# Will this change to a Trainium2 kernel pass its check?

The kernel runs 3 model parts in a row (electra, cnx2, lstm) on the 8 cores of one Trainium2 chip. It is written with Tile and Bass and kept as a source tree under src/, which a build step joins into one file. The check builds it, runs it in the instruction-level simulator with the race detector on, and compares the outputs with a reference. The source before the change passes.

## The change

~~~diff
--- a/src/cnx2/conv.py
+++ b/src/cnx2/conv.py
@@ -27,6 +27,7 @@
     copied = [(act, act(nc.scalar.activation(half("c_u", 0), us[0], Act.Copy)))]
     pe.hold(nc.vector, conved[1])
     copied.append((dve, dve(nc.vector.tensor_copy(out=half("c_u", 1), in_=us[1]))))
+    spin(env, s, (1, 0), 1)
     total = s.take((2, 1))[:, PAD:PAD + OWN]
     for h in range(2):
         copied[h][0].hold(nc.tensor, copied[h][1])
--- a/src/cnx2/layer.py
+++ b/src/cnx2/layer.py
@@ -1,7 +1,6 @@
 from src.cnx2 import conv, ffn, finish, prepare, response
 from src.common.exchange import Mail
 from src.common.pe import spin
-from src.electra import leave
 def run(env, s, loads):
     h_mail, a_mail, y_mail = ([Mail(env, f"c_{n}{h}", renew=h == 1) for h in range(2)] for n in "hay")
     z_mail = Mail(env, "c_z", renew=True)
@@ -18,18 +17,15 @@
         if b == 0:
             prepare.diagonals(env, s, 1, 2, 5)
         load(h_mail[1])
-        spin(env, s, (1, 0), (13, 16)[b])
-        if b == 1:
-            s.need(env.nc.gpsimd, "c_hall1")
-            leave.share(env, s)
+        spin(env, s, (1, 0), (13, 20)[b])
         ffn.up(env, s, b)
         response.share(env, s, b, z_mail)
         ffn.down(env, s, b, 0, a_mail, {1: lambda: response.weigh(env, s)})
         ffn.down(env, s, b, 1, y_mail, {})
         finish.add(env, s)
         response.factor(env, s)
+        load(y_mail[1])
         if b == 0:
-            load(y_mail[1])
             prepare.diagonals(env, s, 1, 5, 7)
         spin(env, s, (2, 0), 4)
         finish.add_weighed(env, s, b == 1)
--- a/src/electra/ffn.py
+++ b/src/electra/ffn.py
@@ -1,7 +1,7 @@
 from concourse import mybir
 from concourse.alu_op_type import AluOpType as Op
 from src.common import tables
-from src.common.pe import transpose
+from src.common.pe import spin, transpose
 from src.electra.config import D, KEEP
 from src.electra.rows import normalize
 Act = mybir.ActivationFunctionType
@@ -17,6 +17,7 @@
         ps = s.take(bank)[:, 0:KEEP]
         dve.hold(nc.tensor, marks[k])
         m = pe(transpose(env, ps, a["e_nx"][:, 128 * k:128 * k + 128], ident[0:KEEP, 0:KEEP]))
+        spin(env, s, (3, 1), 1 if k < 3 else 3)
         if k % 2:
             pe.hold(nc.scalar, m)
             evac.append((act, act(nc.scalar.activation(a["e_nT"][:, k, :], ps, Act.Identity, bias=col[:, 4 + k:5 + k], scale=col[:, k:k + 1]))))
--- a/src/electra/leave.py
+++ b/src/electra/leave.py
@@ -1,7 +1,7 @@
 from concourse import mybir
 from concourse.alu_op_type import AluOpType as Op
 from src.common.exchange import Mail
-from src.common.pe import transpose
+from src.common.pe import spin, transpose
 from src.electra.config import A_ROWS, B_ROWS, HALO, KEEP, WIN
 Act = mybir.ActivationFunctionType
 def turn(env, s, marks):
@@ -11,6 +11,7 @@
         ps = s.take(bank)[:, 0:WIN]
         dve.hold(nc.tensor, marks[k])
         m = pe(transpose(env, ps, a["e_nx"][0:WIN, 128 * k:128 * k + 128], ident[0:WIN, 0:WIN]))
+        spin(env, s, (3, 1), 1 if k < 3 else 5)
         if k % 2:
             pe.hold(nc.scalar, m)
             s.give(bank, act, act(nc.scalar.activation(xb[:, k, :], ps, Act.Identity, bias=col[:, 12 + k:13 + k], scale=col[:, 8 + k:9 + k])))
--- a/src/lstm/layer.py
+++ b/src/lstm/layer.py
@@ -2,6 +2,7 @@
 from src.common import tables
 from src.common.exchange import Mail
 from src.common.pe import spin
+from src.electra import leave
 from src.lstm import prepare, rows
 from src.lstm.config import GROUP, SLOTS, STEPS
 from src.lstm.post import Post
@@ -61,6 +62,8 @@
         rec.bias(i + 1)
         rec.gates_x(i + 1, range(0, 8))
     rec.share(i)
+    if i == 3:
+        leave.share(env, s)
     for name in names:
         if name.split(".")[1] in SENDS and not name.endswith("share_out"):
             stage(posts, name)
--- a/src/schedule.py
+++ b/src/schedule.py
@@ -27,12 +27,11 @@
         thin = lambda queue, a, b: lloads.w_back(env, queue)[a:b]
         w0, w1 = (cloads.weights(env, b) for b in range(2))
         electra.run(env, s, cloads.small(env, 0),
-                    lambda: w0[0:1] + thin("sp", 0, 18) + w0[1:] + lloads.initial(env),
+                    lambda: w0 + thin("sp", 0, 18) + lloads.initial(env),
                     lambda i: ((lloads.state(env), cloads.small(env, 1)), (thin("pool", 18, 32),))[i])
         w_in, mlp = lloads.w_in(env), lloads.mlp(env)
         wo, up, md = mlp[0:8], mlp[8:12], mlp[12:15]
-        pauses = [w1[0:1] + w_in[0:3], w1[1:] + w_in[3:6], w_in[6:8], lloads.mlp_small(env) + wo[0:2] + up[0:1], wo[2:4] + up[1:2],
-                  wo[4:6] + up[2:3], wo[6:8] + up[3:4], md[0:1], [], md[1:2], md[2:3]]
+        pauses = [w1[0:1], w1[1:] + w_in[0:6], w_in[6:8], up + lloads.mlp_small(env), wo[0:4], wo[4:8], md[0:1], [], md[1:2], [], md[2:3]]
         cnx2.run(env, s, pauses)
         posts = lstm.run(env, s, pauses)
         banks = [b[:] for b in env.arena.banks]
~~~

## Review

Nothing has been read yet. The change moves leave.share from cnx2 to lstm, moves load(y_mail[1]) and adds spins. What order of loads and layers does src/schedule.py set before the change?

~~~text
$ cat -n src/schedule.py | sed -n '1,44p'
1	from src.cnx2 import layer as cnx2
2	from src.cnx2 import loads as cloads
3	from src.common import columns, constants, exchange
4	from src.common.lines import section
5	from src.common.map import place
6	from src.electra import layer as electra
7	from src.electra import leave
8	from src.electra import loads as eloads
9	from src.lstm import layer as lstm
10	from src.lstm import loads as lloads
11	from src.lstm import rows as lrows
12	def start(env, s):
13	    nc, groups = env.nc, env.stream.issue_groups
14	    x, small = eloads.first(env)
15	    env.stream.issue(s, x)
16	    env.read_core_index("sp")
17	    groups(s, nc.scalar, small[0:2], small[2:3], small[3:])
18	    constants.build(env, s, 3072)
19	    exchange.hello(env, s)
20	    env.read_core_index("pool")
21	    groups(s, nc.gpsimd, eloads.residual(env), eloads.rows(env), columns.loads(env, "e_stage", eloads.vectors(env)))
22	def run(env):
23	    place(env.arena)
24	    constants.identity(env)
25	    with section(env, "main") as s:
26	        start(env, s)
27	        thin = lambda queue, a, b: lloads.w_back(env, queue)[a:b]
28	        w0, w1 = (cloads.weights(env, b) for b in range(2))
29	        electra.run(env, s, cloads.small(env, 0),
30	                    lambda: w0[0:1] + thin("sp", 0, 18) + w0[1:] + lloads.initial(env),
31	                    lambda i: ((lloads.state(env), cloads.small(env, 1)), (thin("pool", 18, 32),))[i])
32	        w_in, mlp = lloads.w_in(env), lloads.mlp(env)
33	        wo, up, md = mlp[0:8], mlp[8:12], mlp[12:15]
34	        pauses = [w1[0:1] + w_in[0:3], w1[1:] + w_in[3:6], w_in[6:8], lloads.mlp_small(env) + wo[0:2] + up[0:1], wo[2:4] + up[1:2],
35	                  wo[4:6] + up[2:3], wo[6:8] + up[3:4], md[0:1], [], md[1:2], md[2:3]]
36	        cnx2.run(env, s, pauses)
37	        posts = lstm.run(env, s, pauses)
38	        banks = [b[:] for b in env.arena.banks]
39	        for line in (s.pe, s.act, s.dve):
40	            s.done(line, line.n, *banks)
41	    leave.store(env)
42	    lrows.store(env)
43	    for p in posts:
44	        p.store()
~~~

In src/cnx2/layer.py, what stands around leave.share and around load(y_mail[1])?

~~~text
$ cat -n src/cnx2/layer.py | sed -n '1,43p'
1	from src.cnx2 import conv, ffn, finish, prepare, response
2	from src.common.exchange import Mail
3	from src.common.pe import spin
4	from src.electra import leave
5	def run(env, s, loads):
6	    h_mail, a_mail, y_mail = ([Mail(env, f"c_{n}{h}", renew=h == 1) for h in range(2)] for n in "hay")
7	    z_mail = Mail(env, "c_z", renew=True)
8	    def load(mail):
9	        env.stream.issue(s, loads.pop(0), gate=(mail.sent, mail.sent.n))
10	    s.meet(env.nc.scalar, env.nc.vector)
11	    for b in range(2):
12	        conv.norm(env, s, conv.conv(env, s, b, lambda k: k % 4 if b == 0 else k))
13	        conv.share(env, s, h_mail)
14	        if b == 0:
15	            finish.enter(env, s)
16	        finish.residual(env, s, b)
17	        prepare.fold_up(env, s, b)
18	        if b == 0:
19	            prepare.diagonals(env, s, 1, 2, 5)
20	        load(h_mail[1])
21	        spin(env, s, (1, 0), (13, 16)[b])
22	        if b == 1:
23	            s.need(env.nc.gpsimd, "c_hall1")
24	            leave.share(env, s)
25	        ffn.up(env, s, b)
26	        response.share(env, s, b, z_mail)
27	        ffn.down(env, s, b, 0, a_mail, {1: lambda: response.weigh(env, s)})
28	        ffn.down(env, s, b, 1, y_mail, {})
29	        finish.add(env, s)
30	        response.factor(env, s)
31	        if b == 0:
32	            load(y_mail[1])
33	            prepare.diagonals(env, s, 1, 5, 7)
34	        spin(env, s, (2, 0), 4)
35	        finish.add_weighed(env, s, b == 1)
36	    for h in range(2):
37	        s.need(env.nc.gpsimd, f"c_y1{h}")
38	        m = h_mail[h].send(env, env.arena["y1all"][:, h, :, :], env.arena["c_y1"][:, h, :], "repeat", "R p f -> S p R f")
39	        s.note(f"y1all{h}", (h_mail[h].arrived, m))
40	        h_mail[h].close(s, [f"c_hall{h}", "y1all"], [f"c_h{h}", "c_y1"])
41	        for mail in (a_mail[h], y_mail[h]):
42	            mail.close(s, ["c_recv"], ["c_send"])
43	    z_mail.close(s, ["c_sizes"], ["c_ssq"])
~~~

In src/lstm/layer.py, at which step would the moved leave.share stand, and what consumes its result?

~~~text
$ cat -n src/lstm/layer.py | sed -n '1,80p'
1	from concourse import mybir
2	from src.common import tables
3	from src.common.exchange import Mail
4	from src.common.pe import spin
5	from src.lstm import prepare, rows
6	from src.lstm.config import GROUP, SLOTS, STEPS
7	from src.lstm.post import Post
8	from src.lstm.recur import Recurrence
9	Act = mybir.ActivationFunctionType
10	PLAN = {
11	    4: ["0.project"], 5: ["0.share_x"], 6: ["0.stats", "0.turn"], 7: ["0.up01"], 8: ["0.up2", "1.project"], 9: ["1.share_x", "0.down"],
12	    10: ["0.share_parts", "1.stats", "1.turn"], 11: ["0.total", "0.share_out", "1.up01"],
13	}
14	STORES = {8: "e_y0all", 9: "l_y1r"}
15	TAIL = ["2.project", "2.share_x", "1.up2", "1.down", "2.stats", "x 1.share_parts", "2.turn", "2.up", "2.down",
16	        "2.share_parts", "1.total", "1.share_out", "2.total", "2.share_out"]
17	SENDS = ("share_x", "share_parts", "share_out")
18	def run(env, s, loads):
19	    mails = {n: Mail(env, f"l_{n}") for n in ("x", "p0", "p1", "o0", "o1", "o2")}
20	    posts, rec = [Post(env, s, g, mails["x"], mails[f"p{g % 2}"], mails[f"o{g}"]) for g in range(3)], Recurrence(env, s)
21	    tables.warm(env, s, Act.Sigmoid)
22	    rows.gather(env, s)
23	    for i in range(STEPS):
24	        step(env, s, rec, posts, i)
25	        if loads:
26	            env.stream.issue(s, loads.pop(0), gate=(rec.mails[i % 2].sent, rec.mails[i % 2].sent.n))
27	        if i in STORES:
28	            s.done(rec.mails[i % 2].sent, rec.mails[i % 2].sent.n, STORES[i])
29	    assert not loads
30	    rec.close()
31	    rec.mails[(STEPS - 1) % 2].arrived.hold(env.nc.vector, rec.arrived[STEPS])
32	    posts[2].keep(STEPS - 1)
33	    tables.warm(env, s, Act.Sqrt)
34	    for name in TAIL:
35	        if name.startswith("x "):
36	            s.need(env.nc.gpsimd, "xall2")
37	        stage(posts, name.removeprefix("x "))
38	    return posts
39	def stage(posts, name):
40	    g, what = name.split(".")
41	    getattr(posts[int(g)], what)()
42	def step(env, s, rec, posts, i):
43	    nc, names = env.nc, PLAN.get(i, [])
44	    if i == 0:
45	        env.stream.hold(nc.tensor, "l_bin", "l_win", "l_wback")
46	        s.need(nc.tensor, "part", "l_start")
47	        rec.bias(0)
48	        rec.gates_h(0, stop=False)
49	        s.need(nc.tensor, "y1t_first0")
50	        rec.gates_x(0, (0, 1, 2, 6, 7, 8))
51	        s.need(nc.tensor, "y1t_first1")
52	        rec.ready = s.pe(rec.gates_x(0, (3, 4, 5, 9, 10, 11), stop=True))
53	        s.need(nc.tensor, "y1t")
54	    else:
55	        rec.gates_h(i)
56	        for e in (nc.vector, nc.gpsimd):
57	            rec.mails[(i - 1) % 2].arrived.hold(e, rec.arrived[i])
58	        posts[(i - 1) // GROUP].keep(i - 1)
59	    rec.cell(i)
60	    if i + 1 < STEPS:
61	        rec.bias(i + 1)
62	        rec.gates_x(i + 1, range(0, 8))
63	    rec.share(i)
64	    for name in names:
65	        if name.split(".")[1] in SENDS and not name.endswith("share_out"):
66	            stage(posts, name)
67	    if i + 1 < STEPS:
68	        rec.gates_x(i + 1, range(8, SLOTS))
69	    if i < 4:
70	        spin(env, s, (3, 1), 5)
71	    for name in names:
72	        if name.split(".")[1] not in SENDS or name.endswith("share_out"):
73	            stage(posts, name)
74	    if 4 < i < STEPS - 1:
75	        spin(env, s, (3, 1), 2)
76	    if i in (0, 1, 2):
77	        rows.turn(env, s, i)
78	    if i in (1, 2, 7):
79	        posts[{1: 0, 2: 1, 7: 2}[i]].residual()
80	    if i == 4:
~~~

Before the change src/cnx2/layer.py pops three load groups, and src/lstm/layer.py pops the rest. The change lets cnx2 pop a fourth group. How does src/common/exchange.py implement send, close and renew?

~~~text
$ cat -n src/common/exchange.py | sed -n '1,28p'
1	from src.common.lines import Line
2	ARRIVED = 16
3	class Mail:
4	    def __init__(self, env, name, renew=False):
5	        self.name, self.renew, self.outs = name, renew, []
6	        self.arrived = Line(env.tc, f"{name}_in", ARRIVED, fresh=True)
7	        env.transfers.append(self.arrived)
8	        self.own(env)
9	    def own(self, env):
10	        self.sent = Line(env.tc, f"{self.name}_out{len(self.outs) or ''}", env.nc.gpsimd.remote_dma_broadcast_local_sem_inc)
11	        self.outs.append(self.sent)
12	        env.transfers.append(self.sent)
13	    def send(self, env, dst, src, kind, pattern, **sizes):
14	        if self.renew and self.sent.n:
15	            self.own(env)
16	        env.nc.gpsimd.remote_dma_broadcast_einops(dst, src, self.arrived.sem, self.sent.sem, sizes=sizes or None, **{kind: pattern})
17	        self.arrived.n += ARRIVED
18	        self.sent.n += self.sent.step
19	        return self.arrived.n
20	    def close(self, s, dst, src):
21	        s.done(self.arrived, self.arrived.n, *dst)
22	        for sent in self.outs:
23	            s.done(sent, sent.n, *src)
24	def hello(env, s):
25	    a, mail = env.arena, Mail(env, "hello")
26	    s.need(env.nc.gpsimd, "half")
27	    mail.send(env, a["hello"][:].rearrange("p (r f) -> p r f", f=1), a["half"][0:1, 0:1], "repeat", "R p f -> S p R f")
28	    mail.close(s, ["hello"], ["half"])
~~~

Each Mail with renew has its own sent line per send. In src/common/stream.py, what does issue with a gate wait on, on which queue, and who counts?

~~~text
$ cat -n src/common/stream.py | sed -n '1,34p'
1	RING = 16
2	LOADED = 16
3	class Load:
4	    def __init__(self, name, dst, src):
5	        self.name, self.dst, self.src = name, dst, src
6	class Stream:
7	    def __init__(self, env):
8	        self.env, self.at, self.own, self.here = env, 0, 0, {}
9	        self.ring = [env.tc.alloc_semaphore(f"load{i}") for i in range(RING)]
10	    def issue(self, s, loads, gate=None):
11	        eng = self.env.nc.sync
12	        if gate and loads:
13	            gate[0].hold(eng, gate[1])
14	        for load in loads:
15	            slot, turn = self.at % RING, self.at // RING
16	            self.at += 1
17	            if turn:
18	                eng.wait_ge(self.ring[slot], LOADED * turn)
19	            self.start(s, eng, load, self.ring[slot], LOADED * (turn + 1))
20	    def issue_groups(self, s, eng, *groups):
21	        for group in groups:
22	            self.own += 1
23	            sem = self.env.tc.alloc_semaphore(f"own{self.own}")
24	            for load in group:
25	                self.start(s, eng, load, sem, LOADED * len(group))
26	    def start(self, s, eng, load, sem, count):
27	        eng.dma_start(out=load.dst, in_=load.src).then_inc(sem, LOADED)
28	        self.here.setdefault(load.name, []).append((sem, count))
29	        s.done_at.setdefault((sem, count), []).append(self.env.arena[load.name][:])
30	    def hold(self, engine, *names, first=None):
31	        for name in names:
32	            last = {sem.num: (sem, count) for sem, count in self.here[name][:first]}
33	            for sem, count in last.values():
34	                engine.wait_ge(sem, count)
~~~

How do take, give, need, note, done and hold work in src/common/lines.py?

~~~text
$ cat -n src/common/lines.py | sed -n '1,45p'
1	from contextlib import contextmanager
2	class Line:
3	    def __init__(self, tc, name, step=1, fresh=False):
4	        self.sem, self.step, self.n, self.name = tc.alloc_semaphore(name, fresh=fresh), step, 0, name
5	    def __call__(self, inst):
6	        inst.then_inc(self.sem, self.step)
7	        self.n += self.step
8	        return self.n
9	    def hold(self, engine, mark):
10	        engine.wait_ge(self.sem, mark)
11	class Section:
12	    def __init__(self, env, done):
13	        self.env, self.done_at, self.board, self.credit = env, done, {}, {}
14	        self.pe, self.act, self.dve, self.pool = env.lines
15	    def done(self, line, mark, *names):
16	        whole = [self.env.arena[n][:] if isinstance(n, str) else self.env.arena.pair_of(n) for n in names]
17	        self.done_at.setdefault((line.sem, mark), []).extend(whole)
18	    def close_lines(self):
19	        for line in (*self.env.lines, *self.env.transfers):
20	            if line.n:
21	                self.done_at.setdefault((line.sem, line.n), [])
22	    def note(self, name, *marks):
23	        self.board[name] = marks
24	    def need(self, engine, *names):
25	        for name in names:
26	            for line, mark in self.board[name]:
27	                line.hold(engine, mark)
28	    def meet(self, *engines):
29	        for engine in engines:
30	            for line in self.env.lines:
31	                line.hold(engine, line.n)
32	    def give(self, bank, line, mark):
33	        self.credit[bank] = (line, mark)
34	    def take(self, bank):
35	        if bank in self.credit:
36	            line, mark = self.credit.pop(bank)
37	            line.hold(self.env.nc.tensor, mark)
38	        return self.env.arena.banks[bank[0]][:, bank[1], :]
39	@contextmanager
40	def section(env, name):
41	    done = {}
42	    with env.tc.tile_critical(name=name, done=done):
43	        sec = Section(env, done)
44	        yield sec
45	        sec.close_lines()
~~~

Where does src/common/map.py place the tiles, and by what rule do they share bytes?

~~~text
$ cat -n src/common/map.py | sed -n '1,17p'
1	from src.cnx2 import plan as cnx2
2	from src.common import constants
3	from src.common.arena import TOTAL
4	from src.electra import plan as electra
5	from src.lstm import plan as lstm
6	def place(a):
7	    small = a.stack(0, constants.PLAN + cnx2.CONSTS + cnx2.SHARED + lstm.CONSTS)
8	    weights = a.stack(small, electra.WEIGHTS)
9	    assert a.stack(small, lstm.MLP + lstm.POST_ROWS) <= weights
10	    kept = a.stack(weights, electra.KEPT + cnx2.MAIL + cnx2.KEPT)
11	    state = a.stack(kept, lstm.STATE)
12	    bridge = a.stack(state, electra.CONSTS + electra.BRIDGE)
13	    work = max(a.stack(bridge, electra.FRONT), a.stack(bridge, electra.BACK), a.stack(state, cnx2.WORK))
14	    cweights = a.stack(work, cnx2.WEIGHTS)
15	    assert a.stack(work, lstm.POST) <= cweights
16	    end = a.stack(cweights, lstm.RECUR + lstm.STORED)
17	    assert end <= TOTAL
~~~

In src/common/pe.py, what does spin write and read, and is it counted on a semaphore?

~~~text
$ cat -n src/common/pe.py | sed -n '1,9p'
1	def zero(env, bank):
2	    a = env.arena
3	    return env.nc.tensor.matmul(bank, lhsT=a["ones"][:], rhs=a["zeros"][:], start=True, stop=True)
4	def spin(env, s, bank, n):
5	    ps = s.take(bank)
6	    for _ in range(n):
7	        zero(env, ps)
8	def transpose(env, out, src, ident):
9	    return env.nc.tensor.matmul(out, lhsT=src, rhs=ident, start=True, stop=True)
~~~

Hazards named. First, a spin can overwrite a bank still in use: (1, 0) in conv, (3, 1) between the transposes of src/electra/ffn.py and of src/electra/leave.py. Second, the gate on y_mail[1].sent. Third, the ring slots of reordered loads. Fourth, MLP loads over electra weights. Fifth, gpsimd loses its c_hall1 wait. In src/electra/ffn.py, who holds bank (3, 1) before, during and after the transposes?

~~~text
$ cat -n src/electra/ffn.py | sed -n '1,72p'
1	from concourse import mybir
2	from concourse.alu_op_type import AluOpType as Op
3	from src.common import tables
4	from src.common.pe import transpose
5	from src.electra.config import D, KEEP
6	from src.electra.rows import normalize
7	Act = mybir.ActivationFunctionType
8	HALF = D // 2
9	GROUP = 4
10	BANKS = ((3, 0), (3, 1), (1, 0), (1, 1))
11	def up(env, s, marks, beside):
12	    nc, a, ident, col, pe, act, dve = env.nc, env.arena, env.arena["ident"], env.arena["col_a"], s.pe, s.act, s.dve
13	    evac = []
14	    s.need(nc.scalar, "col_a")
15	    for k in range(4):
16	        bank = (1 + k // 2, k % 2)
17	        ps = s.take(bank)[:, 0:KEEP]
18	        dve.hold(nc.tensor, marks[k])
19	        m = pe(transpose(env, ps, a["e_nx"][:, 128 * k:128 * k + 128], ident[0:KEEP, 0:KEEP]))
20	        if k % 2:
21	            pe.hold(nc.scalar, m)
22	            evac.append((act, act(nc.scalar.activation(a["e_nT"][:, k, :], ps, Act.Identity, bias=col[:, 4 + k:5 + k], scale=col[:, k:k + 1]))))
23	        else:
24	            pe.hold(nc.vector, m)
25	            evac.append((dve, dve(nc.vector.tensor_scalar(out=a["e_nT"][:, k, :], in0=ps, scalar1=col[:, k:k + 1], scalar2=col[:, 4 + k:5 + k], op0=Op.mult, op1=Op.add))))
26	        s.give(bank, *evac[k])
27	    tables.warm(env, s, Act.Gelu_apprx_tanh)
28	    beside()
29	    for line, m in evac:
30	        line.hold(nc.tensor, m)
31	    env.stream.hold(nc.tensor, "e_brow")
32	    done = []
33	    for g in range(4):
34	        bank = s.take(BANKS[g])
35	        env.stream.hold(nc.tensor, "e_wup", first=g + 1)
36	        for i in range(GROUP):
37	            m, ps = GROUP * g + i, bank[:, 128 * i:128 * i + KEEP]
38	            nc.tensor.matmul(ps, lhsT=a["e_brow"][:, 128 * m:128 * m + 128], rhs=a["ones"][:, 0:KEEP], start=True, stop=False)
39	            for k in range(4):
40	                mm = nc.tensor.matmul(ps, lhsT=a["e_wup"][:, k, 128 * m:128 * m + 128], rhs=a["e_nT"][:, k, :], start=False, stop=k == 3)
41	        mark = pe(mm)
42	        pe.hold(nc.scalar, mark)
43	        src = bank.rearrange("p (i c) -> p i c", i=GROUP)[:, :, 0:KEEP]
44	        done.append(act(nc.scalar.activation(a["e_hid"][:, GROUP * g:GROUP * g + GROUP, :], src, Act.Gelu_apprx_tanh)))
45	        s.give(BANKS[g], act, done[g])
46	    tables.warm(env, s, Act.Sqrt)
47	    s.done(pe, pe.n, "e_wup", "e_brow", "e_nT")
48	    s.done(act, act.n, "e_nT")
49	    s.done(dve, dve.n, "e_nT")
50	    return done
51	def down(env, s, hid):
52	    nc, a, vec, pe, pool = env.nc, env.arena, env.arena["e_vec"], s.pe, s.pool
53	    parts = []
54	    for half in range(2):
55	        env.stream.hold(nc.tensor, "e_wdown", first=half + 1)
56	        ps = s.take((0, half))[0:KEEP, 0:HALF]
57	        for k in range(16):
58	            if half == 0 and k % GROUP == 0:
59	                s.act.hold(nc.tensor, hid[k // GROUP])
60	            mm = nc.tensor.matmul(ps, lhsT=a["e_hid"][:, k, :], rhs=a["e_wdown"][:, k, HALF * half:HALF * half + HALF], start=k == 0, stop=k == 15)
61	        parts.append((ps, pe(mm)))
62	    s.note("e_weights_free", (pe, pe.n))
63	    marks = normalize(env, s, parts, "e_x1")
64	    s.dve.hold(nc.gpsimd, marks[-1])
65	    m = pool(nc.gpsimd.tensor_tensor(out=a["e_y0"][:], in0=a["e_nx"][:], in1=vec[:, 4, :], op=Op.mult))
66	    pool.hold(nc.gpsimd, m)
67	    s.note("e_y0", (pool, pool(nc.gpsimd.tensor_tensor(out=a["e_y0"][:], in0=a["e_y0"][:], in1=vec[:, 5, :], op=Op.add))))
68	    s.done(pe, pe.n, "e_hid", "e_wdown")
69	    s.done(s.act, s.act.n, "e_hid", "e_mv")
70	    s.done(s.dve, s.dve.n, "e_t", "e_stats", "e_mv", "e_nx")
71	    s.done(pool, pool.n, "e_vec", "e_bias", "e_x1", "e_nx", "e_y0")
72	    return marks
~~~

In src/electra/ffn.py, up gives back each bank that it takes; down takes (0, 0) and (0, 1) and has no give in its own lines. Over the whole of src/, where are banks taken, given, spun or indexed directly?

~~~text
$ grep -rnE 'take\(|give\(|banks|spin\(|credit|bank = ' src
src/electra/layer.py:14:    spin(env, s, (2, 0), 8)
src/electra/layer.py:16:    spin(env, s, (2, 0), 6)
src/electra/layer.py:23:    spin(env, s, (2, 0), 8)
src/electra/rows.py:26:        s.give((0, h), dve, m)
src/electra/rows.py:38:        ps = s.take((0, half))[0:KEEP, 0:HALF]
src/electra/leave.py:10:        bank = (1 + k // 2, k % 2)
src/electra/leave.py:11:        ps = s.take(bank)[:, 0:WIN]
src/electra/leave.py:16:            s.give(bank, act, act(nc.scalar.activation(xb[:, k, :], ps, Act.Identity, bias=col[:, 12 + k:13 + k], scale=col[:, 8 + k:9 + k])))
src/electra/leave.py:19:            s.give(bank, dve, dve(nc.vector.tensor_scalar(out=xb[:, k, :], in0=ps, scalar1=col[:, 8 + k:9 + k], scalar2=col[:, 12 + k:13 + k], op0=Op.mult, op1=Op.add)))
src/electra/ffn.py:16:        bank = (1 + k // 2, k % 2)
src/electra/ffn.py:17:        ps = s.take(bank)[:, 0:KEEP]
src/electra/ffn.py:26:        s.give(bank, *evac[k])
src/electra/ffn.py:34:        bank = s.take(BANKS[g])
src/electra/ffn.py:45:        s.give(BANKS[g], act, done[g])
src/electra/ffn.py:56:        ps = s.take((0, half))[0:KEEP, 0:HALF]
src/electra/attend.py:20:            ps = s.take((n % 2, i))
src/electra/attend.py:25:        peaked[n] = dve(nc.vector.tensor_reduce(out=a["e_max"][:, n:n + 1], in_=a.banks[n % 2][:, :, 0:320], axis=mybir.AxisListType.XY, op=Op.max, negate=True))
src/electra/attend.py:30:        expd[n] = act(nc.scalar.activation(a["e_p"][:, n % 2, :].rearrange("p (i c) -> p i c", i=2), a.banks[n % 2][:, :, 0:320], Act.Exp,
src/electra/attend.py:33:            s.give((n % 2, i), act, expd[n])
src/electra/attend.py:40:        p, pt, bank = a["e_p"][:, n % 2, :], a["e_pT"][:, n % 2, :, :], (2, n % 2)
src/electra/attend.py:41:        ps = s.take(bank)
src/electra/attend.py:50:        s.give(bank, act, copied[n])
src/electra/attend.py:52:        pt, t, bank = a["e_pT"][:, n % 2, :, :], ORDER[n], (3, n % 2)
src/electra/attend.py:53:        mx = s.take(bank)[0:64, 0:128]
src/electra/attend.py:61:        s.give(bank, dve, kept[n])
src/electra/qkv.py:13:        bank = (t % 2, t // 2 % 2)
src/electra/qkv.py:14:        ps = s.take(bank)
src/electra/qkv.py:25:        s.give(bank, *copied[t])
src/electra/qkv.py:29:        qk, v = a.banks[2][:, t // 4, 128 * (t % 4):128 * (t % 4) + 128], a.banks[3][:, 0, 64 * t:64 * t + 64]
src/electra/qkv.py:38:        m = dve(nc.vector.tensor_scalar(out=a["e_qT"][:, cols], in0=a.banks[2][0:64, i, 0:width], scalar1=a["e_bqk32"][0:64, :], scalar2=0.125, op0=Op.add, op1=Op.mult))
src/electra/qkv.py:40:        s.give((2, i), act, act(nc.scalar.activation(a["e_kT"][:, cols], a.banks[2][64:128, i, 0:width], Act.Identity, bias=a["e_bqk32"][64:128, :])))
src/electra/qkv.py:57:    m = dve(nc.vector.tensor_copy(out=a["e_v"][:], in_=a.banks[3][:, 0, 0:320].rearrange("p (t e) -> p t e", t=TILES)))
src/electra/qkv.py:58:    s.give((3, 0), dve, m)
src/cnx2/layer.py:21:        spin(env, s, (1, 0), (13, 16)[b])
src/cnx2/layer.py:34:        spin(env, s, (2, 0), 4)
src/cnx2/response.py:26:    bank, den = s.take((0, 0))[:, PAD:PAD + 24], a["c_den"]
src/cnx2/response.py:33:    s.give((0, 0), dve, m)
src/cnx2/conv.py:13:        ps = s.take((0, h))[:, PAD:PAD + HALF]
src/cnx2/conv.py:24:    us = [a.banks[0][:, h, PAD:PAD + HALF].rearrange("p (k t) -> p k t", k=HK) for h in range(2)]
src/cnx2/conv.py:30:    total = s.take((2, 1))[:, PAD:PAD + OWN]
(98 lines in all)
~~~

In src/cnx2/ffn.py, which waits stand before each send of a_mail and y_mail, and which banks does it take?

~~~text
$ cat -n src/cnx2/ffn.py | sed -n '1,80p'
1	from concourse import mybir
2	from concourse.alu_op_type import AluOpType as Op
3	from src.cnx2.config import COL, HK, KT, MT, OWN, PAD, POS, WIN
4	from src.common.pe import zero
5	from src.common.views import windows
6	Act = mybir.ActivationFunctionType
7	UP = ((3, 0), (3, 1), (2, 1))
8	DOWN = (((0, 0), (0, 1), (1, 0), (1, 1), (2, 0), (2, 1)), ((3, 0), (3, 1), (0, 0), (0, 1), (1, 0), (1, 1)))
9	def up(env, s, b):
10	    nc, a, pe, act, dve = env.nc, env.arena, s.pe, s.act, s.dve
11	    s.need(nc.tensor, f"c_wup{b}", "ones", "zeros")
12	    for k in range(KT if b == 0 else 0):
13	        zero(env, s.take((k // 2, k % 2)))
14	    ps = [s.take(bank)[:, PAD:PAD + POS] for bank in UP]
15	    hall = [a[f"c_hall{h}"][:].rearrange("p r (k t) -> p r k t", k=HK) for h in range(2)]
16	    def part(m, h):
17	        for i in range(HK):
18	            k = HK * h + i
19	            mm = nc.tensor.matmul(ps[m].rearrange("p (r t) -> p r t", t=OWN), lhsT=a[f"c_wup{b}"][:, k, 128 * m:128 * m + 128],
20	                                  rhs=hall[h][:, :, i, :], start=k == 0, stop=k == KT - 1)
21	        return mm
22	    s.need(nc.tensor, "c_hall0")
23	    part(0, 0)
24	    part(1, 0)
25	    s.need(nc.tensor, "c_hall1")
26	    marks = [pe(part(0, 1)), pe(part(1, 1))]
27	    part(2, 0)
28	    marks.append(pe(part(2, 1)))
29	    for m in range(MT):
30	        pe.hold(nc.scalar, marks[m])
31	        g = act(nc.scalar.activation(a["c_hid"][:, m, :], ps[m], Act.Gelu_apprx_tanh, bias=a[f"c_bup{b}"][:, m:m + 1]))
32	        s.give(UP[m], act, g)
33	        s.note(f"c_hid{m}", (act, g))
34	        act.hold(nc.vector, g)
35	        q = dve(nc.vector.scalar_tensor_tensor(out=a["c_junk"][:, m, :], in0=a["c_hid"][:, m, :], scalar=1.0, in1=a["c_hid"][:, m, :], op0=Op.mult, op1=Op.mult, accum_out=a["c_ssq"][:, m:m + 1]))
36	    s.note("c_ssq", (dve, q))
37	    s.done(pe, pe.n, "c_hall0", "c_hall1", f"c_wup{b}")
38	    s.done(act, g, f"c_bup{b}")
39	    s.done(dve, dve.n, "c_junk", "c_ssq")
40	def down(env, s, b, part, mails, hooks):
41	    nc, a, pe, act, dve = env.nc, env.arena, s.pe, s.act, s.dve
42	    w, hid, ls = a[f"c_wdown{b}"], a[("c_hid", "c_hidg")[part]], a[f"c_col{b}"][:, COL["ls"]:COL["ls"] + KT]
43	    banks, ps, evac = DOWN[part], {}, []
44	    def product(k, ms):
45	        if k not in ps:
46	            ps[k] = s.take(banks[k])
47	            if banks[k][0] == 3:
48	                for edge in (slice(0, PAD), slice(PAD + POS, 2 * PAD + POS)):
49	                    nc.tensor.matmul(ps[k][:, edge], lhsT=a["ones"][:], rhs=a["zeros"][:, 0:PAD], start=True, stop=True)
50	        for m in ms:
51	            mm = nc.tensor.matmul(ps[k][:, PAD:PAD + POS], lhsT=w[:, m, 128 * k:128 * k + 128], rhs=hid[:, m, :], start=m == 0, stop=m == MT - 1)
52	        return mm
53	    if part == 0:
54	        env.stream.hold(nc.tensor, f"c_wdown{b}")
55	        for m in (0, 1):
56	            s.need(nc.tensor, f"c_hid{m}")
57	            for k in range(KT - 1):
58	                product(k, [m])
59	        s.need(nc.tensor, "c_hid2")
60	    else:
61	        s.need(nc.tensor, f"c_hidg{MT - 1}")
62	    for e in (nc.scalar, nc.vector):
63	        for mail in mails:
64	            mail.sent.hold(e, mail.sent.n)
65	    for k in range(KT):
66	        mark = pe(product(k, range(MT) if part or k == KT - 1 else [MT - 1]))
67	        src = windows(ps[k], 0, OWN, 8, WIN)
68	        dst = a["c_send"][:, 2 * part + k // HK, :, :].rearrange("p s (k t) -> p s k t", k=HK)[:, :, k % HK, :]
69	        if k % 2 == 0:
70	            pe.hold(nc.scalar, mark)
71	            evac.append((act, act(nc.scalar.activation(dst, src, Act.Copy, scale=ls[:, k:k + 1]))))
72	        else:
73	            pe.hold(nc.vector, mark)
74	            evac.append((dve, dve(nc.vector.tensor_scalar_mul(dst, src, ls[:, k:k + 1]))))
75	        s.give(banks[k], *evac[k])
76	        if k in hooks:
77	            hooks[k]()
78	        if k % HK == HK - 1:
79	            h = k // HK
80	            for line, m in evac[-2:]:
~~~

In src/cnx2, banks (1, 0) and (1, 1) go through give in ffn.down. Over src/, where do e_y0, e_y0all, c_hall1 and the y_mail lines appear, and which holds name l_wmdown?

~~~text
$ grep -rnE 'e_y0|c_hall|c_recv|l_wmdown|y1all|columns\.turn' src
src/electra/rows.py:11:    columns.turn(env, s, "e_stage", 16, (0, 1), "col_a")
src/electra/plan.py:24:KEPT = [("e_y0", (KEEP, D), BF16), ("e_y0all", (KEEP, HEADS, D), BF16)]
src/electra/leave.py:30:    a, mail = env.arena, Mail(env, "e_y0")
src/electra/leave.py:31:    s.need(env.nc.gpsimd, "e_y0")
src/electra/leave.py:32:    mail.send(env, a["e_y0all"][:], a["e_y0"][:], "repeat", "R p f -> S p R f")
src/electra/leave.py:33:    mail.close(s, ["e_y0all"], ["e_y0"])
src/electra/leave.py:36:    al = a["e_y0all"]
src/electra/ffn.py:65:    m = pool(nc.gpsimd.tensor_tensor(out=a["e_y0"][:], in0=a["e_nx"][:], in1=vec[:, 4, :], op=Op.mult))
src/electra/ffn.py:67:    s.note("e_y0", (pool, pool(nc.gpsimd.tensor_tensor(out=a["e_y0"][:], in0=a["e_y0"][:], in1=vec[:, 5, :], op=Op.add))))
src/electra/ffn.py:71:    s.done(pool, pool.n, "e_vec", "e_bias", "e_x1", "e_nx", "e_y0")
src/cnx2/layer.py:23:            s.need(env.nc.gpsimd, "c_hall1")
src/cnx2/layer.py:38:        m = h_mail[h].send(env, env.arena["y1all"][:, h, :, :], env.arena["c_y1"][:, h, :], "repeat", "R p f -> S p R f")
src/cnx2/layer.py:39:        s.note(f"y1all{h}", (h_mail[h].arrived, m))
src/cnx2/layer.py:40:        h_mail[h].close(s, [f"c_hall{h}", "y1all"], [f"c_h{h}", "c_y1"])
src/cnx2/layer.py:42:            mail.close(s, ["c_recv"], ["c_send"])
src/cnx2/plan.py:14:    ("c_send", (128, 4, 8, HK * WIN), BF16), ("c_recv", (128, 4, 8, HK * WIN), BF16), ("c_hidg", (128, MT, POS), BF16),
src/cnx2/plan.py:16:MAIL = [("c_hall0", (128, 8, HK * OWN), BF16), ("c_hall1", (128, 8, HK * OWN), BF16)]
src/cnx2/plan.py:17:KEPT = [("c_y1", (128, 2, HK * OWN), BF16), ("y1all", (128, 2, 8, HK * OWN), BF16), ("y1t", (128, KT, POS), BF16)]
src/cnx2/conv.py:68:        m = mails[h].send(env, env.arena[f"c_hall{h}"][:], env.arena[f"c_h{h}"][:], "repeat", "R p f -> S p R f")
src/cnx2/conv.py:69:        s.note(f"c_hall{h}", (mails[h].arrived, m))
src/cnx2/finish.py:20:    s.need(env.nc.tensor, f"c_recv{i}")
src/cnx2/finish.py:22:        mm = env.nc.tensor.matmul(ps, lhsT=a["ident"][:], rhs=a["c_recv"][:, i, r, :], start=r == 0, stop=r == 7)
src/cnx2/finish.py:53:    s.done(s.pe, s.pe.n, "ident", "c_recv")
src/cnx2/ffn.py:15:    hall = [a[f"c_hall{h}"][:].rearrange("p r (k t) -> p r k t", k=HK) for h in range(2)]
src/cnx2/ffn.py:22:    s.need(nc.tensor, "c_hall0")
src/cnx2/ffn.py:25:    s.need(nc.tensor, "c_hall1")
src/cnx2/ffn.py:37:    s.done(pe, pe.n, "c_hall0", "c_hall1", f"c_wup{b}")
src/cnx2/ffn.py:83:            arrived = mails[h].send(env, a["c_recv"][:, i, :, :], a["c_send"][:, i, :, :].rearrange("p s f -> p (s f)"), "rearrange", "R p (S f) -> S p R f")
src/cnx2/ffn.py:84:            s.note(f"c_recv{i}", (mails[h].arrived, arrived))
src/cnx2/prepare.py:7:    columns.turn(env, s, f"c_stage{b}", COLS, bank, f"c_col{b}", f"c_colb{b}")
src/lstm/layer.py:14:STORES = {8: "e_y0all", 9: "l_y1r"}
src/lstm/rows.py:7:    s.need(nc.vector, "y1all0")
src/lstm/rows.py:8:    s.need(nc.scalar, "y1all1")
src/lstm/rows.py:12:            src = a["y1all"][:, h, lo:hi, :].rearrange("p r (k t) -> p r k t", k=HK)
src/lstm/rows.py:20:    s.done(s.dve, s.dve.n, "y1all", "y1t")
src/lstm/rows.py:21:    s.done(s.act, s.act.n, "y1all", "y1t")
src/lstm/plan.py:4:MLP = [("l_wmup", (128, SLOTS, MID), BF16), ("l_wmdown", (128, 3, H), BF16), ("l_wo", (128, SLOTS, UNITS), BF16)]
src/lstm/prepare.py:25:    columns.turn(env, s, "l_stage", 27, (3, 1), "l_col", "l_colb")
src/lstm/post.py:127:        self.env.stream.hold(nc.tensor, "l_wmdown")
src/lstm/post.py:134:                mm = nc.tensor.matmul(ps, lhsT=a["l_hid"][:, m, :], rhs=a["l_wmdown"][:, m, 512 * n:512 * n + 512], start=m == 0, stop=m == 2)
(42 lines in all)
~~~

Outside electra, the listing shows e_y0all only at src/lstm/layer.py line 14. Two points rest on unseen lines: the middle of response.py and of post.py. Does the changed kernel pass the check?

## Verdict

1. The change adds spins, regroups the loads (some come earlier, w_in[0:3] comes later), moves leave.share from cnx2 b=1 to lstm step 3 and drops the gpsimd wait on c_hall1.
2. Spins: take (lines.py 34-38) makes PE wait for the last give. Bank (3, 1) is given by attend.py 61, then ffn.py 45; (1, 0) by leave.py 19 and cnx2/ffn.py 75. Later takes stand behind the spin on PE. Closed.
3. Gate: y_mail[1] renews its sent line per send (exchange.py 14-15), so the b=1 gate meets no later increment. Closed.
4. Memory: l_wmup, l_wmdown and l_wo overlay electra weights (map.py 8-9). The gates follow PE work later than electra's ffn.down. Closed.
5. Ring: each reuse of a slot waits for its full count (stream.py 17-18). Pauses number 11: four pops in cnx2, seven in lstm. Closed.
6. e_y0 and e_y0all have bytes of their own (map.py 10); need on e_y0 and close remain. Closed.
7. The heaviest risk is the lost c_hall1 wait. PE still waits for it (cnx2/ffn.py 25) before the results that a_mail and y_mail send. Likely harmless; the middle of response.py and of post.py was not read, so those stay open with small weight.

Forecast: passes.

## The check

~~~text
tile_stack_electra_cnx2_lstm.py: 41 modules, 1595 lines
Relative error of output 0 in the simulator: 4.167e-03
Relative error of output 1 in the simulator: 5.071e-03
Relative error of output 2 in the simulator: 5.989e-03
1 passed
~~~

## What the pass rests on

The check passed, with relative errors up to 5.989e-03. The store of e_y0all follows the share that moved to lstm step 3, and mail.close lists its arrival. What does lib/concourse/tile.py say that a done entry orders, and an entry with an empty list?

~~~text
$ grep -rnE 'done=|done\[|`done`|done:|_done' lib/concourse/tile.py
(nothing)
~~~

That pattern finds nothing in lib/concourse/tile.py, so what a done entry orders is not shown. Which lines of docs/ describe the done argument of tile_critical and its empty lists?

~~~text
$ grep -rnE 'done=|done.*(tile_critical|semaphore|empty)|tile_critical.*done' docs/trainium-docs/programming-models/02-tile.md
(library or docs, not printed)
~~~

Line 147 of docs/trainium-docs/programming-models/02-tile.md says that a tile listed in done= at more than one key counts as finished once every one of them has been reached; its example at line 140 has a key with an empty list. e_y0all is also listed through STORES. Does the store of e_y0all rest on the arrival of the moved share?

leave.share now sends at lstm step 3, and mail.close in src/electra/leave.py line 33 lists e_y0all under the arrived count 16 of the mail e_y0. The store on sync reads e_y0all after the section. Without that key the tile is finished at the step 8 count of this core's own sent line (src/lstm/layer.py lines 27 and 28), which says nothing of the bytes that the other cores write. The race detector should then likely report a RaceCondition between the store's read and a remote write to e_y0all.

~~~diff
--- a/src/electra/leave.py
+++ b/src/electra/leave.py
@@ -31,7 +31,7 @@
     a, mail = env.arena, Mail(env, "e_y0")
     s.need(env.nc.gpsimd, "e_y0")
     mail.send(env, a["e_y0all"][:], a["e_y0"][:], "repeat", "R p f -> S p R f")
-    mail.close(s, ["e_y0all"], ["e_y0"])
+    mail.close(s, [], ["e_y0"])
 def store(env):
     nc, a, y = env.nc, env.arena, env.outs[0]
     al = a["e_y0all"]
~~~

Data race: the build goes through, and the race detector stops the run with RaceCondition on e_y0all, between the store's read on sync and the remote writes of the mail e_y0.

~~~text
tile_stack_electra_cnx2_lstm.py: 41 modules, 1595 lines
E   concourse.bass_interp.WorkerRaceCondition: Worker process crashed during simulation: 1 (exit code 1), 2 (exit code 1), 3 (exit code 1), 4 (exit code 1), 5 (exit code 1), 6 (exit code 1), 7 (exit code 1), 8 (exit code 1)
E   Worker 1 raised bass_rust.RaceCondition: Multi-core race on timed_kernel/e_y0all_141: prior op issued by core 0, current op issued by core 0 (detected on core 0)
E   READ(timed_kernel/e_y0all_141) without proper synchronization with prior op WRITE(timed_kernel/e_y0all_141) that updates e_y0_in to 2, but this READ only waited on e_y0_in >= 0. The current op is SDMA packets on HWDGE queue of SP (qSPDynamicHW) engines 0,1,2,3,4,5,6,7,8,9,10,11,12,13,14,15 (#67 on engine 0).
E   Prior Instruction I-2444 :  PL RemoteDMABroadcastHostgenTriggerAnt wait:S[pool]>=11 out=[dt.bfloat16@timed_kernel/e_y0all_141_set:[[4096, 86], [1, 4096]]] in=[dt.bfloat16@timed_kernel/e_y0_140_set:[[512, 86], [1, 512]]] contiguous_bytes=1024 remote_sem=171 remote_sem_name=e_y0_in local_sem_update=SyncUpdate(sync_type='semaphore', id=172, ant_name='e_y0_out', update_mode='sem-add-imm', update_value=16, update_reg=None) src_stride_d=0 src_stride_i=262144 src_stride_j=0 dst_stride_s=1024 dst_stride_i=262144 dst_stride_j=0 dim_i=86 dim_j=1 dst_shared=False cce=0 cce_dtype=0 replica_group_size=8 port_peer_only=False  layer=timed_kernel
E   Current Instruction I-4339 :  SP DMACopy wait:S[l_h0_out4]>=16 out=[dt.bfloat16@out_0_set+131072:[[512, 48], [24576, 8], [1, 512]]] in=[dt.bfloat16@timed_kernel/e_y0all_141_set+12288:[[4096, 48], [512, 8], [1, 512]]] queue=qSPDynamicHW mode=Copy oob_is_err=True cce_op=AluOpType.bypass single_packet=False ant_dge_precooked=True  update:S[DMAHW0_88]+=16 layer=timed_kernel
E   Prior WRITE AP: PhysicalAccessPattern(ap=[[4096, 86], [1, 512]], offset=0, dtype=dt.bfloat16, dynamic_ap_info=None, memref='timed_kernel/e_y0all_141', memsetref='timed_kernel/e_y0all_141_set', shape_register=None, bass_ap=None)
E   Current READ AP: PhysicalAccessPattern(ap=[[4096, 48], [512, 8], [1, 512]], offset=12288, dtype=dt.bfloat16, dynamic_ap_info=None, memref='timed_kernel/e_y0all_141', memsetref='timed_kernel/e_y0all_141_set', shape_register=None, bass_ap=None)
E   Shadow view of prior WRITE:1442
E   Shadow view of current READ:1761
E   Prior Instruction Traceback:
E     File "test_sim_stack_electra_cnx2_lstm.py", line 1161, in test_tile_stack_electra_cnx2_lstm
E       _rtest()
E     File "test_sim_stack_electra_cnx2_lstm.py", line 867, in test_tile_stack_electra_cnx2_lstm
E       _ret = tile_stack_electra_cnx2_lstm_kernel(tc, ins, outs)
E     File "src/main.py:13, in tile_stack_electra_cnx2_lstm_kernel
E       schedule__run(common_env__Env(tc, ins, outs))
E     File "src/schedule.py:36, in schedule__run
E       posts = lstm_layer__run(env, s, pauses)
E     File "src/lstm/layer.py:25, in lstm_layer__run
E       lstm_layer__step(env, s, rec, posts, i)
E     File "src/lstm/layer.py:66, in lstm_layer__step
E       electra_leave__share(env, s)
E     File "src/electra/leave.py:33, in electra_leave__share
E       mail.send(env, a["e_y0all"][:], a["e_y0"][:], "repeat", "R p f -> S p R f")
E     File "src/common/exchange.py:16, in send
E       env.nc.gpsimd.remote_dma_broadcast_einops(dst, src, self.arrived.sem, self.sent.sem, sizes=sizes or None, **{kind: pattern})
E     File "concourse/bass.py", line 830, in remote_dma_broadcast_einops
E   Current Instruction Traceback:
E     File "test_sim_stack_electra_cnx2_lstm.py", line 1161, in test_tile_stack_electra_cnx2_lstm
E       _rtest()
E     File "test_sim_stack_electra_cnx2_lstm.py", line 867, in test_tile_stack_electra_cnx2_lstm
E       _ret = tile_stack_electra_cnx2_lstm_kernel(tc, ins, outs)
E     File "src/main.py:13, in tile_stack_electra_cnx2_lstm_kernel
E       schedule__run(common_env__Env(tc, ins, outs))
E     File "src/schedule.py:40, in schedule__run
E       electra_leave__store(env)
E     File "src/electra/leave.py:38, in electra_leave__store
E       nc.sync.dma_start(out=y[256:640, :].rearrange("(r p) d -> p r d", p=electra_config__B_ROWS), in_=al[electra_config__HALO:electra_config__HALO + electra_config__B_ROWS, :, :])
E   caused by RuntimeError: in instruction I-4339: OpDebugInfo(OpDebugInfoData { op_name: None, tensorizer_id: None, filename: Some("tile_stack_electra_cnx2_lstm.py"), lineno: Some(979), bass_funcname: Some("electra_leave__store"), kernel_name: Some("test_tile_stack_electra_cnx2_lstm:timed_kernel"), 
E   (The other workers' errors are in this exception's `raised`, and on stderr.)
1 failed
~~~

## Why

The moved leave.share sends e_y0 into e_y0all at lstm step 3, and mail.close in src/electra/leave.py still lists e_y0all under the arrival semaphore e_y0_in. The changed kernel passed. With e_y0all taken out of that call, the run stopped with RaceCondition: the store's read of e_y0all on the SP queue had waited only on e_y0_in >= 0, while the prior write updates it to 2; the store carried the wait l_h0_out4 >= 16. This bears out the arrival key. The runs do not isolate the added spins, the regrouped loads, the gate on y_mail[1] or the dropped gpsimd wait on c_hall1. In these runs the store of e_y0all held with the arrival of its mail listed in mail.close, and failed when a count of this core's own sends was left without it.

Read before the verdict: src/schedule.py:1-44, src/cnx2/layer.py:1-43, src/lstm/layer.py:1-80, src/common/exchange.py:1-28, src/common/stream.py:1-34, src/common/lines.py:1-45, src/common/map.py:1-17, src/common/pe.py:1-9, src/electra/ffn.py:1-72, src/cnx2/ffn.py:1-80.
